# Will this change to a Trainium2 kernel pass its check?

The kernel runs 3 model parts in a row (pe, gru, lumina) on the 8 cores of one Trainium2 chip. It is written with Tile and Bass and kept as a source tree under src/, which a build step joins into one file. The check builds it, runs it in the instruction-level simulator with the race detector on, and compares the outputs with a reference. The source before the change passes.

## The change

~~~diff
--- a/src/common/consts.py
+++ b/src/common/consts.py
@@ -2,10 +2,7 @@
 import ml_dtypes
 from src.common.names import ALU, BF, F32, P
 ROWS = (
-    ("k_ident", 0, (P, P), BF, "start", "end"),
-    ("k_turn", 256, (P, P), BF, "start", "end"),
-    ("k_head", 512, (P, P), BF, "start", "end"),
-    ("k_ones", 768, (P, P), BF, "start", "end"),
+    ("k_mats", 0, (P, 4, P), BF, "start", "end"),
     ("k_minus", 1024, (P, P), F32, "start", "end"),
     ("k_neghalf", 3200, (P, 1), F32, "start", "end"),
     ("k_eps", 3232, (P, 4), F32, "start", "end"),
@@ -17,12 +14,13 @@
         turn[i + 1, i], turn[i, i + 1] = -1.0, 1.0
     head[:64, :64] = head[64:, 64:] = 1.0 / 64
     return np.concatenate([ident, turn, head, np.ones((P, P))], axis=1).astype(ml_dtypes.bfloat16)
+def name_matrices(sb):
+    sb.k_ident, sb.k_turn, sb.k_head, sb.k_ones = (sb.k_mats[:, i] for i in range(4))
 def load(k, batch):
     nc, sb = k.nc, k.sb
     packed = nc.inline_tensor(tables(), name="const_tables")
     minus = nc.inline_tensor((-np.eye(P)).astype(np.float32), name="const_minus")
-    for i, t in enumerate((sb.k_ident, sb.k_turn, sb.k_head, sb.k_ones)):
-        batch.load(nc.scalar, t[:, :], packed[:, i * P : (i + 1) * P])
+    batch.load(nc.scalar, sb.k_mats[:, :, :].rearrange("p a b -> p (a b)"), packed[:, :])
     batch.load(nc.scalar, sb.k_minus[:, :], minus[:, :])
     nc.gpsimd.memset(sb.k_neghalf[:, :], -0.5)
     for i, eps in enumerate(EPS_COLS):
--- a/src/common/norm.py
+++ b/src/common/norm.py
@@ -10,7 +10,8 @@
     k.act.after(k.pe, mark)
     m = k.act.mark(nc.scalar.activation(out=ln, in_=k.sb.bank(bank)[:, 0:n], func=ACT.Ln, scale=1.0 / width, bias=eps))
     k.act.after(k.act, m)
-    return k.act.mark(nc.scalar.activation(out=rstd, in_=ln, func=ACT.Exp, scale=-0.5))
+    m = k.act.mark(nc.scalar.activation(out=rstd, in_=ln, func=ACT.Exp, scale=-0.5))
+    return m
 def feature_norm(k, x, x_mark, parts, c, sq, ln, rstd, chunks, n, width, eps, banks, out, gain, bias, free=None):
     nc, sb = k.nc, k.sb
     total = sums(k, parts, banks[0], n)
--- a/src/common/rope.py
+++ b/src/common/rope.py
@@ -22,14 +22,15 @@
     cos = sin = done = turned = None
 def rotate(k, raw, raw_mark, n, cos, sin, bank, bank_free, t1, t2, before, outs, adder):
     nc, sb, r = k.nc, k.sb, Turn()
+    r.adder = adder
     ps = sb.bank(bank)[:, 0:n]
     for line in (k.pe, k.pool):
         line.after(*raw_mark)
     k.pe.after(*bank_free)
     r.turned = k.pe.mark(nc.tensor.matmul(ps, lhsT=sb.k_turn[:, :], rhs=raw, start=True, stop=True))
     if before:
-        k.pool.after(adder, before.done)
-        k.dve.after(adder, before.done)
+        k.pool.after(before.adder, before.done)
+        k.dve.after(before.adder, before.done)
     r.cos = k.pool.mark(nc.gpsimd.tensor_mul(t1, raw, cos))
     k.dve.after(k.pe, r.turned)
     r.sin = k.dve.mark(nc.vector.tensor_mul(t2, ps, sin))
--- a/src/common/vectors.py
+++ b/src/common/vectors.py
@@ -1,30 +1,29 @@
 from src.common.names import ALU, BF, F32, P
-EARLY = (("pe_g_a", 8), ("pe_b_a", 8), ("pe_b_q", 1), ("pe_b_k", 1))
-LATE = (
+LIST = (
     ("pe_b_o", 8), ("pe_ls_a", 8), ("pe_g_m", 8), ("pe_b_m", 8), ("pe_b_down", 8), ("pe_ls_m", 8), ("pe_b_up", 32),
     ("lumina_b_mod", 9), ("lumina_cond", 12),
 )
 HEADS = (("lumina_gq", "lumina_g_qn", "lumina_g_qn"), ("lumina_gk", "lumina_g_kn", "lumina_g_kn"), ("lumina_gqk", "lumina_g_qn", "lumina_g_kn"))
 COL, _n = {}, 0
-for _name, _rows in (*EARLY, *LATE):
+for _name, _rows in LIST:
     COL[_name] = (_n, _rows)
     _n += _rows
 for _name, _a, _b in HEADS:
     COL[_name] = (_n, 1)
     _n += 1
-N_EARLY, N_ALL = sum(n for _, n in EARLY), _n
+N_ALL = _n
 ROWS = (
-    ("v_early", 1536, (32, P), BF, "start", "qkv"),
-    ("v_late", 1792, (P, P), BF, "start", "att"),
+    ("v_rows", 1792, (P, P), BF, "start", "att"),
     ("v_cols", 2048, (P, P), F32, "start", "end"),
     ("v_bols", 2560, (P, 8), F32, "start", "end"),
     ("v_bdls", 2592, (P, 8), F32, "start", "end"),
     ("v_ba", 2624, (P, 8), BF, "start", "end"),
+    ("v_ga", 1536, (P, 8), BF, "start", "end"),
+    ("v_gaf", 1568, (P, 8), F32, "start", "end"),
     ("v_cqk", 2656, (P, 2), F32, "start", "end"),
-    ("v_bv", 2688, (1, P), BF, "start", "end"),
-    ("v_st", 2976, (P, 3, 2, 6), F32, "start", "end"),
-    ("v_mv", 3136, (P, 3, 2), F32, "start", "end"),
-    ("v_rs", 3168, (P, 3), F32, "start", "end"),
+    ("v_st", 1600, (P, 3, 2, 6), F32, "start", "end"),
+    ("v_mv", 1760, (P, 3, 2), F32, "start", "end"),
+    ("v_rs", 3840, (P, 3), F32, "start", "end"),
 )
 def col(k, name, i=0, count=1):
     at, rows = COL[name]
@@ -34,37 +33,28 @@
     flat = ap[:, :].flatten() if len(ap.shape) == 2 else ap[:]
     return flat.rearrange("(r p) -> r p", p=P)
 def load_early(k, batch):
-    at = 0
-    for name, n in EARLY:
-        batch.load(k.nc.sync, k.sb.v_early[at : at + n, :], rows_of(k.ins[name]))
-        at += n
-    batch.load(k.nc.sync, k.sb.v_bv[:, :], k.ins["pe_b_v"][:].rearrange("(r p) -> r p", r=1))
+    sb, ins, engine = k.sb, k.ins, k.nc.scalar
+    batch.load(engine, sb.v_ga[:, :], ins["pe_g_a"][:].rearrange("(p c) -> p c", c=8))
+    batch.load(engine, sb.v_ba[:, :], ins["pe_b_a"][:].rearrange("(p c) -> p c", c=8))
+    for i, name in enumerate(("pe_b_q", "pe_b_k", "pe_b_v")):
+        batch.load(engine, sb.v_bqkv[:, i], ins[name][:].rearrange("(r p) -> r p", r=1))
 def load_late(k, batch):
-    ins, engine = k.ins, k.nc.gpsimd
-    for name, n in LATE:
-        at = COL[name][0] - N_EARLY
-        batch.load(engine, k.sb.v_late[at : at + n, :], rows_of(ins[name]))
+    ins, engine = k.ins, k.nc.sync
+    for name, n in LIST:
+        batch.load(engine, k.sb.v_rows[COL[name][0] : COL[name][0] + n, :], rows_of(ins[name]))
     for name, a, b in HEADS:
-        at = COL[name][0] - N_EARLY
+        at = COL[name][0]
         for i, src in enumerate((a, b)):
-            batch.load(engine, k.sb.v_late[at : at + 1, 64 * i : 64 * i + 64], ins[src][:].rearrange("(r p) -> r p", r=1))
-def turn_early(k, batch, bank):
+            batch.load(engine, k.sb.v_rows[at : at + 1, 64 * i : 64 * i + 64], ins[src][:].rearrange("(r p) -> r p", r=1))
+def turn(k, batch, bank, free):
     nc, sb = k.nc, k.sb
-    ps = sb.bank_bf(bank)[:, 0:N_EARLY]
-    batch.done(k.pe)
-    m = k.pe.mark(nc.tensor.transpose(ps, sb.v_early[0:N_EARLY, :], sb.k_ident[0:N_EARLY, 0:N_EARLY]))
-    k.dve.after(k.pe, m)
-    nc.vector.tensor_copy(sb.v_ba[:, :], ps[:, 8:16])
-    return k.dve.mark(nc.vector.tensor_copy(sb.v_cols[:, 0:N_EARLY], ps))
-def turn_late(k, batch, bank, free):
-    nc, sb = k.nc, k.sb
-    n = N_ALL - N_EARLY
+    n = N_ALL
     ps = sb.bank_bf(bank)[:, 0:n]
     batch.done(k.pe)
     k.pe.after(*free)
-    m = k.pe.mark(nc.tensor.transpose(ps, sb.v_late[0:n, :], sb.k_ident[0:n, 0:n]))
+    m = k.pe.mark(nc.tensor.transpose(ps, sb.v_rows[0:n, :], sb.k_ident[0:n, 0:n]))
     k.dve.after(k.pe, m)
-    m = k.dve.mark(nc.vector.tensor_copy(sb.v_cols[:, N_EARLY:N_ALL], ps))
+    m = k.dve.mark(nc.vector.tensor_copy(sb.v_cols[:, 0:n], ps))
     k.dve.after(k.dve, m)
     nc.vector.tensor_mul(sb.v_bols[:, :], col(k, "pe_b_o", 0, 8), col(k, "pe_ls_a", 0, 8))
     return k.dve.mark(nc.vector.tensor_mul(sb.v_bdls[:, :], col(k, "pe_b_down", 0, 8), col(k, "pe_ls_m", 0, 8)))
--- a/src/main.py
+++ b/src/main.py
@@ -18,6 +18,7 @@
         self.stream, self.x = Stream(tc, self.sp), Exchange(tc, nc)
         self.up_done = {}
         self.sb = Arena(tc.nc, [*consts.ROWS, *vectors.ROWS, *pe_plan.ROWS, *gru_plan.ROWS, *lumina_plan.ROWS])
+        consts.name_matrices(self.sb)
 def input_shard_spec():
     by_column = (None, EIGHT)
     by_row = (EIGHT, None)
--- a/src/pe/attention.py
+++ b/src/pe/attention.py
@@ -12,9 +12,9 @@
     _, _, t0, n, _, _ = CHUNKS[j]
     tiles = n // P
     def unit(h, t, i):
-        q = sb.pe_qa[0:64, h, t0 + t * P : t0 + (t + 1) * P]
+        q = sb.pe_qa[:, h, t0 + t * P : t0 + (t + 1) * P]
         k0, width = PIECES[i]
-        softmax.max_unit(k, s.max_ring, q, sb.pe_ka[0:64, h], k0, width, sb.pe_m2[:, j % 2, h * 4 + t, i : i + 1])
+        softmax.max_unit(k, s.max_ring, q, sb.pe_ka[:, h], k0, width, sb.pe_m2[:, j % 2, h * 4 + t, i : i + 1])
     def finish():
         k.dve.after(*s.max_ring.read[s.max_ring.count - 1])
         for h in range(2):
@@ -34,7 +34,7 @@
             t, h = units[i]
             k.pe.after(k.act, s.rows[j, h])
             free = (k.pe, s.weighed.get((j - 1, t, h)))
-            scored[i] = softmax.score_unit(k, s.score_ring, sb.pe_qa[0:65, h, t0 : t0 + n], sb.pe_ka[0:65, h, t * P : (t + 1) * P], n, SCALE, probs[h][:, t, 0:n], free)
+            scored[i] = softmax.score_unit(k, s.score_ring, sb.pe_qa[:, h, t0 : t0 + n], sb.pe_ka[:, h, t * P : (t + 1) * P], n, SCALE, probs[h][:, t, 0:n], free)
         if beside:
             beside.pop(0)()
         if i >= 2:
@@ -56,10 +56,14 @@
         s.divided[j, h] = k.dve.mark(nc.vector.tensor_mul(sb.pe_mix[mine, :, own : own + each], src, rec))
     k.pool.after(k.dve, s.divided[j, 1])
     k.x.scatter(f"mix{j}", sb.pe_mixall[:, :, own : own + each], sb.pe_mix[:, :, own : own + each])
-def run(k, p, x_mark):
+def run(k, p):
     s = State()
-    k.pe.after(k.pool, p.turns[len(CHUNKS) - 1, 1].done)
-    k.pe.after(k.dve, x_mark)
+    last = len(CHUNKS) - 1
+    for i in range(len(CHUNKS)):
+        for which in range(2):
+            k.pe.after(p.turns[i, which].adder, p.turns[i, which].done)
+    k.pe.after(k.dve, p.values[last])
+    k.nc.scalar.preload_act_table_set("natural_log_exp_and_others")
     for unit in max_units(k, s, 0):
         unit()
     for j in range(len(CHUNKS)):
--- a/src/pe/first.py
+++ b/src/pe/first.py
@@ -1,39 +1,46 @@
-from src.common import rope, vectors
-from src.pe import load, norm, project
+from src.common import rope
+from src.pe import norm, project
 from src.pe.config import CHUNKS, TILES, columns
+LAST = {3: 0, 7: 1, 9: 2}
+def blank(k):
+    nc, sb = k.nc, k.sb
+    nc.vector.memset(sb.pe_va[:, :, 64:192], 1.0)
+    nc.vector.memset(sb.pe_qa[64:128, :, :], 0.0)
+    m = k.dve.mark(nc.vector.memset(sb.pe_ka[64:128, :, :], 0.0))
+    k.dve.after(k.dve, m)
+    return k.dve.mark(nc.vector.memset(sb.pe_ka[64:65, :, :], 1.0))
 def run(k, loads):
-    nc, sb = k.nc, k.sb
+    sb = k.sb
     n, p = norm.Norm(), project.Chunks()
-    nc.vector.memset(sb.pe_va[:, :, 64:192], 1.0)
-    ones = k.dve.mark(nc.vector.memset(sb.pe_ka[64:65, :, :], 1.0))
+    blank(k)
     loads.consts.done(k.pe)
-    cols = vectors.turn_early(k, loads.early, 0)
     norm.stats(k, n, 0, loads.x[0])
-    scaled, bias = project.fold(k, loads.qkv, cols)
     norm.rows(k, n, 0)
     norm.stats(k, n, 1, loads.x[1])
+    norm.rows(k, n, 1)
+    norm.scale(k, n, 0)
     norm.turn(k, n, 0, (0, 1))
-    norm.rows(k, n, 1)
-    loads.angles.done(k.pool)
-    jobs = [(sb.pe_angn[:, i, c[0] : c[0] + c[1]], columns(out, c)) for c in CHUNKS for i, out in enumerate((sb.pe_cosT, sb.pe_sinT))]
-    tables = rope.tables(k, jobs, sb.pe_angx, (4, 5))
+    scaled, bias = project.fold(k, loads.qkv, loads.early)
     marks = {}
-    for t in range(2, TILES + 3):
+    for t in range(2, TILES + 4):
         if t < TILES:
             norm.stats(k, n, t, loads.x[t])
+            norm.rows(k, n, t)
         if t - 1 < TILES:
+            norm.scale(k, n, t - 1)
             norm.turn(k, n, t - 1, (0, 1))
-        if t < TILES:
-            norm.rows(k, n, t)
-        if t - 3 in (3, 7, 9):
-            i = (3, 7, 9).index(t - 3)
-            project.turn(k, p, i, CHUNKS[i], tables)
+        if t == 3:
+            loads.angles.done(k.pool)
+            jobs = [(sb.pe_angn[:, i, c[0] : c[0] + c[1]], columns(out, c)) for c in CHUNKS for i, out in enumerate((sb.pe_cosT, sb.pe_sinT))]
+            tables = rope.tables(k, jobs, sb.pe_angx, (4, 5))
+        i = LAST.get(t - 3)
+        if i is not None:
+            project.turn(k, p, i, CHUNKS[i], tables, k.dve if i == 2 else k.pool)
             project.values(k, p, i, CHUNKS[i], marks[i][2], bias)
-        if t - 1 in (3, 7, 9):
-            i = (3, 7, 9).index(t - 1)
-            ready = [(k.act, n.copied[t - 1]), (k.dve, scaled)]
-            marks[i] = project.products(k, p, i, CHUNKS[i], ready)
+        i = LAST.get(t - 1)
+        if i is not None:
+            marks[i] = project.products(k, p, i, CHUNKS[i], [(k.act, n.copied[t - 1]), (k.dve, scaled)])
             project.raw(k, p, i, CHUNKS[i][3], marks[i])
-    k.norms, k.ones = n, ones
+    k.norms = n
     return p
 
--- a/src/pe/layer.py
+++ b/src/pe/layer.py
@@ -12,12 +12,12 @@
         self.x = [Batch(tc, f"x{t}") for t in range(TILES)]
 def start(k):
     loads = Loads(k)
-    vectors.load_early(k, loads.early)
     load.x_tiles(k, loads.x)
+    vectors.load_late(k, loads.late)
     consts.load(k, loads.consts)
     load.projection_weights(k, loads.qkv)
+    vectors.load_early(k, loads.early)
     load.angles(k, loads.angles)
-    vectors.load_late(k, loads.late)
     return loads
 def run(k):
     nc, sb = k.nc, k.sb
@@ -26,13 +26,14 @@
     for key, out, in_ in (*load.output_weights(k), *load.up_weights(k), *load.down_weights(k)[:5]):
         k.stream.push(key, out, in_)
     projected = first.run(k, loads)
-    k.sp.after(k.pool, projected.turns[2, 1].done)
+    for which in range(2):
+        k.sp.after(projected.turns[2, which].adder, projected.turns[2, which].done)
     load.own_rows(k, loads.own)
     for key, out, in_ in load.down_weights(k)[5:]:
-        k.stream.push(key, out, in_, [(k.pool, k.norms.rows[TILES - 1])])
-    late = vectors.turn_late(k, loads.late, 0, (k.act, k.norms.copied[8]))
-    x_mark = output.own_transposed(k, loads.own, (0, 1), ((k.dve, late), (k.act, k.norms.copied[9])))
-    s = attention.run(k, projected, x_mark)
+        k.stream.push(key, out, in_, [(k.dve, k.norms.rows[TILES - 1])])
+    s = attention.run(k, projected)
+    cols = vectors.turn(k, loads.late, 0, s.max_ring.read[s.max_ring.count - 2])
+    x_mark = output.own_transposed(k, loads.own, (2, 3), (s.max_ring.read[s.max_ring.count - 1],) * 2)
     h2 = output.run(k, x_mark, s)
     act, x2_mark = mlp.up(k, h2)
     gru_layer.prefetch(k)
--- a/src/pe/load.py
+++ b/src/pe/load.py
@@ -15,7 +15,7 @@
     batch.load(nc.sync, sb.pe_xo[0:32, 1], mine[0:1, 8:10].squeeze(0))
 def projection_weights(k, batch):
     for i, name in enumerate(("pe_w_q", "pe_w_k", "pe_w_v")):
-        batch.load(k.nc.scalar, k.sb.w_qkv[:, :, i * 128 : (i + 1) * 128], k.ins[name][:, :].rearrange("(k p) n -> p k n", p=128))
+        batch.load(k.nc.scalar, k.sb.w_qkv[:, i], k.ins[name][:, :].rearrange("(p k) n -> p k n", k=8))
 def output_weights(k):
     src = k.ins["pe_w_o"][:, :].rearrange("(k p) n -> p k n", p=128)
     return [(f"w_o{i}", k.sb.w_o[:, 4 * i : 4 * i + 4], src[:, 4 * i : 4 * i + 4]) for i in range(2)]
--- a/src/pe/norm.py
+++ b/src/pe/norm.py
@@ -3,12 +3,11 @@
 from src.pe.config import CHUNKS, EPS, KC
 class Norm:
     def __init__(self):
-        self.stats, self.rows, self.turned, self.copied = {}, {}, {}, {}
+        self.stats, self.roots, self.rows, self.turned, self.copied = {}, {}, {}, {}, {}
 def stats(k, s, t, x_batch):
     nc, sb, slot = k.nc, k.sb, t % 3
     x = sb.pe_x[:, t]
     x_batch.done(k.dve)
-    k.dve.after(k.pool, s.rows.get(t - 3))
     nc.vector.bn_stats(sb.v_st[:, slot, 0], x[:, 0:512])
     m = k.dve.mark(nc.vector.bn_stats(sb.v_st[:, slot, 1], x[:, 512:1024]))
     k.dve.after(k.dve, m)
@@ -18,18 +17,22 @@
     rs = sb.v_rs[:, slot : slot + 1]
     k.pool.after(k.dve, s.stats[t])
     k.pool.chain(nc.gpsimd.tensor_scalar_add(rs, sb.v_mv[:, slot, 1:2], EPS))
-    k.pool.chain(consts.inverse_root(k, rs, 1))
-    k.pool.after(k.pe, s.turned.get(t - 2))
-    s.rows[t] = k.pool.mark(
-        nc.gpsimd.tensor_scalar(out=sb.pe_hn[:, t % 2], in0=sb.pe_x[:, t], scalar1=sb.v_mv[:, slot, 0:1], scalar2=rs, op0=ALU.subtract, op1=ALU.mult)
+    s.roots[t] = k.pool.mark(consts.inverse_root(k, rs, 1))
+def scale(k, s, t):
+    nc, sb, slot = k.nc, k.sb, t % 3
+    k.dve.after(k.pool, s.roots[t])
+    k.dve.after(k.dve, s.stats[t])
+    k.dve.after(k.pe, s.turned.get(t - 2))
+    s.rows[t] = k.dve.mark(
+        nc.vector.tensor_scalar(out=sb.pe_hn[:, t % 2], in0=sb.pe_x[:, t], scalar1=sb.v_mv[:, slot, 0:1], scalar2=sb.v_rs[:, slot : slot + 1], op0=ALU.subtract, op1=ALU.mult)
     )
 def turn(k, s, t, banks):
     nc, sb, bank = k.nc, k.sb, banks[t % 2]
     ps = sb.bank_bf(bank).rearrange("p (k t) -> p k t", k=KC)
-    k.pe.after(k.pool, s.rows[t])
+    k.pe.after(k.dve, s.rows[t])
     k.pe.after(k.act, s.copied.get(t - 2))
     for c in range(KC):
-        inst = nc.tensor.transpose(ps[:, c], sb.pe_hn[:, t % 2, c * P : (c + 1) * P], sb.k_ident[:, :])
+        inst = nc.tensor.transpose(ps[:, c], sb.pe_hn[:, t % 2, c:1024:KC], sb.k_ident[:, :])
     s.turned[t] = k.pe.mark(inst)
     first, blocks, at, n, _, _ = CHUNKS[min(t // 4, 2)]
     dst = sb.pe_hT[:, :, at : at + n].rearrange("p k (c i b) -> p k i c b", c=8, i=blocks)[:, :, t - first]
--- a/src/pe/plan.py
+++ b/src/pe/plan.py
@@ -3,7 +3,7 @@
 X_TILES = W_DN + 45056
 DN_HEAD = 20
 ROWS = (
-    ("w_qkv", W_QKV, (P, 8, 384), BF, "start", "qkv"),
+    ("w_qkv", W_QKV, (P, 3, 8, P), BF, "start", "qkv"),
     ("w_o", W_O, (P, 8, 1024), BF, "start", "wo"),
     ("w_up", W_UP, (P, 8, 8, 512), BF, "start", "up"),
     ("w_dn", W_DN, (P, DN_HEAD, 1024), BF, "start", "down"),
@@ -21,6 +21,7 @@
     ("pe_cosT", A0 + 44544, (P, 1280), BF, "start", "qkv"),
     ("pe_sinT", A0 + 47104, (P, 1280), BF, "start", "qkv"),
     ("pe_mixall", A0 + 49664, (P, 8, 160), BF, "start", "wo"),
+    ("v_bqkv", A0 + 53504, (1, 3, P), BF, "start", "qkv"),
     ("pe_angn", A0 + 52224, (P, 2, 10, 32), BF, "start", "qkv"),
     ("pe_angx", W_DN + 43008, (P, 8, 2, 32, 2), BF, "start", "qkv"),
     ("pe_PT0", A0, (P, 10, 512), BF, "att", "att"),
--- a/src/pe/project.py
+++ b/src/pe/project.py
@@ -1,28 +1,30 @@
-from src.common import rope, vectors
+from src.common import rope
 from src.common.names import ACT, ALU, P
 from src.pe.config import CHUNKS, KC
 BANK_Q, BANK_K, BANKS_TURN, BANKS_V = 2, 3, (4, 5), (6, 7)
-def fold(k, weights, cols):
+def fold(k, weights, early):
     nc, sb = k.nc, k.sb
     weights.done(k.pe)
-    k.pe.after(k.dve, cols)
+    early.done(k.pe)
     ps, pv = sb.bank(BANK_Q), sb.bank(BANK_K)[:, 0:P]
     for i in range(2):
         for c in range(KC):
-            inst = nc.tensor.matmul(ps[:, i : i + 1], lhsT=sb.w_qkv[:, c, i * P : (i + 1) * P], rhs=sb.v_ba[:, c : c + 1], start=(c == 0), stop=(c == KC - 1))
+            nc.tensor.matmul(ps[:, i : i + 1], lhsT=sb.w_qkv[:, i, c], rhs=sb.v_ba[:, c : c + 1], start=(c == 0), stop=False)
+        inst = nc.tensor.matmul(ps[:, i : i + 1], lhsT=sb.v_bqkv[:, i], rhs=sb.k_ones[0:1, 0:1], start=False, stop=True)
     qk = k.pe.mark(inst)
     for c in range(KC):
-        nc.tensor.matmul(pv, lhsT=sb.v_ba[:, c : c + 1].broadcast_to([P, P]), rhs=sb.w_qkv[:, c, 256:384], start=(c == 0), stop=False)
-    v = k.pe.mark(nc.tensor.matmul(pv, lhsT=sb.k_ones[0:1, :], rhs=sb.v_bv[:, :], start=False, stop=True))
+        nc.tensor.matmul(pv, lhsT=sb.v_ba[:, c : c + 1].broadcast_to([P, P]), rhs=sb.w_qkv[:, 2, c], start=(c == 0), stop=False)
+    v = k.pe.mark(nc.tensor.matmul(pv, lhsT=sb.k_ones[0:1, :], rhs=sb.v_bqkv[:, 2], start=False, stop=True))
+    early.done(k.dve)
+    gains = k.dve.mark(nc.vector.tensor_copy(sb.v_gaf[:, :], sb.v_ga[:, :]))
     k.dve.after(k.pe, qk)
-    at = vectors.COL["pe_b_q"][0]
-    nc.vector.tensor_add(sb.v_cqk[:, :], ps[:, 0:2], sb.v_cols[:, at : at + 2])
+    nc.vector.tensor_copy(sb.v_cqk[:, :], ps[:, 0:2])
     k.act.after(k.pe, v)
     bias = k.act.mark(nc.scalar.copy(sb.pe_cvb[:, :], pv))
     k.dve.after(k.pe, v)
-    k.dve.after(k.dve, cols)
+    k.dve.after(k.dve, gains)
     for c in range(KC):
-        inst = nc.vector.tensor_scalar_mul(sb.w_qkv[:, c], sb.w_qkv[:, c], vectors.col(k, "pe_g_a", c))
+        inst = nc.vector.tensor_scalar_mul(sb.w_qkv[:, :, c], sb.w_qkv[:, :, c], sb.v_gaf[:, c : c + 1])
     return k.dve.mark(inst), bias
 class Chunks:
     def __init__(self):
@@ -37,14 +39,14 @@
         ps = sb.bank(bank)[:, 0:n]
         k.pe.after(k.act, s.raw.get((i - 1, which)))
         for c in range(KC):
-            inst = nc.tensor.matmul(ps, lhsT=sb.w_qkv[:, c, which * P : (which + 1) * P], rhs=sb.pe_hT[:, c, t0 : t0 + n], start=(c == 0), stop=(c == KC - 1))
+            inst = nc.tensor.matmul(ps, lhsT=sb.w_qkv[:, which, c], rhs=sb.pe_hT[:, c, t0 : t0 + n], start=(c == 0), stop=(c == KC - 1))
         marks.append(k.pe.mark(inst))
     ps = sb.bank(BANKS_V[i % 2])[:, 0:n]
     k.pe.after(k.dve, s.values.get(i - 2))
     for t in range(n // P):
         for c in range(KC):
             at = t0 + t * P
-            inst = nc.tensor.matmul(ps[:, t * P : (t + 1) * P], lhsT=sb.pe_hT[:, c, at : at + P], rhs=sb.w_qkv[:, c, 256:384], start=(c == 0), stop=(c == KC - 1))
+            inst = nc.tensor.matmul(ps[:, t * P : (t + 1) * P], lhsT=sb.pe_hT[:, c, at : at + P], rhs=sb.w_qkv[:, 2, c], start=(c == 0), stop=(c == KC - 1))
     marks.append(k.pe.mark(inst))
     return marks
 def raw(k, s, i, n, marks):
@@ -56,7 +58,7 @@
         s.raw[i, which] = k.act.mark(
             k.nc.scalar.activation(out=k.sb.pe_qb[:, which, 0:n], in_=k.sb.bank(bank)[:, 0:n], func=ACT.Identity, bias=k.sb.v_cqk[:, which : which + 1], scale=1.0)
         )
-def turn(k, s, i, chunk, tables):
+def turn(k, s, i, chunk, tables, adder):
     sb = k.sb
     _, _, t0, n, _, _ = chunk
     cols = slice(t0, t0 + n)
@@ -67,7 +69,7 @@
         before = s.turns.get((i - 1, which))
         s.turns[i, which] = rope.rotate(
             k, sb.pe_qb[:, which, 0:n], (k.act, s.raw[i, which]), n, sb.pe_cosT[:, cols], sb.pe_sinT[:, cols], BANKS_TURN[which],
-            (k.dve, before.sin if before else None), sb.pe_t1[:, which, 0:n], sb.pe_t2[:, which, 0:n], before, outs, k.pool,
+            (k.dve, before.sin if before else None), sb.pe_t1[:, which, 0:n], sb.pe_t2[:, which, 0:n], before, outs, adder,
         )
 def values(k, s, i, chunk, mark, bias):
     nc, sb = k.nc, k.sb
--- a/src/schedule.py
+++ b/src/schedule.py
@@ -9,7 +9,6 @@
         y, (wide, narrow), small = pe.run(k)
         y0.send(k, 0, 128, sb.pe_y0n[:, 0], (k.act, wide))
         y0.send(k, 128, 32, sb.pe_y0n[0:32, 1], (k.dve, narrow))
-        k.x.departed(k.pool, k.x.sent)
     with k.tc.tile_critical(name="gru_lumina"):
         lumina.prefetch_late(k)
         beside = lumina.Beside(k)
~~~

## Review

The diff moves own_transposed behind attention.run, drops the x_mark argument of attention.run, moves several v_ tiles to new offsets and removes departed in src/schedule.py. Which lines of src/ define or use own_transposed, x_mark, max_ring, departed, pe_xo, v_cols, v_bols and vectors.col, and so may depend on the new order?

~~~text
$ grep -rnE 'own_transposed|x_mark|max_ring|departed|pe_xo|v_cols|v_bols|v_bdls|col\(k|\.ones\b|norms\.' src
src/pe/first.py:37:    k.norms, k.ones = n, ones
src/pe/output.py:6:def own_transposed(k, batch, banks, free):
src/pe/output.py:14:            nc.tensor.transpose(ps[:, i, 0:P], sb.pe_xo[:, 0, c * P : (c + 1) * P], sb.k_ident[:, :])
src/pe/output.py:15:            inst = nc.tensor.transpose(ps[:, i, P:OWN], sb.pe_xo[0:32, 1, c * P : (c + 1) * P], sb.k_ident[0:32, 0:32])
src/pe/output.py:19:def run(k, x_mark, attention):
src/pe/output.py:21:    bias = sb.v_bols[:, :].unsqueeze(2).broadcast_to([P, KC, OWN])
src/pe/output.py:22:    k.dve.after(k.dve, x_mark)
src/pe/output.py:30:    for line, mark in (attention.max_ring.read[u] for u in range(attention.max_ring.count - 2, attention.max_ring.count)):
src/pe/output.py:41:            nc.vector.scalar_tensor_tensor(out=sb.pe_x2[:, m], in0=ps, scalar=vectors.col(k, "pe_ls_a", m), in1=sb.pe_x2[:, m], op0=ALU.mult, op1=ALU.add)
src/pe/output.py:48:        sb.k_eps[:, 0:1], BANKS_NORM, sb.pe_h2[:, :, :], lambda i: vectors.col(k, "pe_g_m", i), lambda i: vectors.col(k, "pe_b_m", i),
src/pe/layer.py:32:        k.stream.push(key, out, in_, [(k.pool, k.norms.rows[TILES - 1])])
src/pe/layer.py:33:    late = vectors.turn_late(k, loads.late, 0, (k.act, k.norms.copied[8]))
src/pe/layer.py:34:    x_mark = output.own_transposed(k, loads.own, (0, 1), ((k.dve, late), (k.act, k.norms.copied[9])))
src/pe/layer.py:35:    s = attention.run(k, projected, x_mark)
src/pe/layer.py:36:    h2 = output.run(k, x_mark, s)
src/pe/mlp.py:20:        act[j] = k.act.mark(nc.scalar.activation(out=sb.pe_hid[:, j], in_=ps, func=ACT.Gelu_apprx_tanh, bias=vectors.col(k, "pe_b_up", j), scale=1.0))
src/pe/mlp.py:23:    bias = sb.v_bdls[:, :].unsqueeze(2).broadcast_to([P, KC, OWN])
src/pe/mlp.py:43:            nc.vector.scalar_tensor_tensor(out=sb.pe_y0[:, m], in0=ps, scalar=vectors.col(k, "pe_ls_m", m), in1=sb.pe_x2[:, m], op0=ALU.mult, op1=ALU.add)
src/pe/mlp.py:57:        k.x.departed(line, k.x.sent)
src/pe/project.py:19:    nc.vector.tensor_add(sb.v_cqk[:, :], ps[:, 0:2], sb.v_cols[:, at : at + 2])
src/pe/project.py:25:        inst = nc.vector.tensor_scalar_mul(sb.w_qkv[:, c], sb.w_qkv[:, c], vectors.col(k, "pe_g_a", c))
src/pe/plan.py:33:    ("pe_xo", A0 + 44544, (P, 2, 1024), BF, "att", "att"),
src/pe/attention.py:8:        self.max_ring, self.score_ring = softmax.Pass(BANKS_MAX), softmax.Pass(BANKS_SCORE)
src/pe/attention.py:17:        softmax.max_unit(k, s.max_ring, q, sb.pe_ka[0:64, h], k0, width, sb.pe_m2[:, j % 2, h * 4 + t, i : i + 1])
src/pe/attention.py:19:        k.dve.after(*s.max_ring.read[s.max_ring.count - 1])
src/pe/attention.py:23:            s.rows[j, h] = softmax.max_rows(k, m, mark, tiles, s.max_ring, sb.pe_qa[64:65, h, t0 : t0 + n])
src/pe/attention.py:59:def run(k, p, x_mark):
src/pe/attention.py:62:    k.pe.after(k.dve, x_mark)
src/pe/load.py:14:    batch.load(nc.sync, sb.pe_xo[:, 0], mine[0:1, 0:8].squeeze(0))
src/pe/load.py:15:    batch.load(nc.sync, sb.pe_xo[0:32, 1], mine[0:1, 8:10].squeeze(0))
src/schedule.py:12:        k.x.departed(k.pool, k.x.sent)
src/schedule.py:19:        k.x.departed(k.pool, k.x.sent)
src/common/norm.py:14:def feature_norm(k, x, x_mark, parts, c, sq, ln, rstd, chunks, n, width, eps, banks, out, gain, bias, free=None):
src/common/norm.py:19:    k.dve.after(k.dve, x_mark)
src/common/consts.py:19:    return np.concatenate([ident, turn, head, np.ones((P, P))], axis=1).astype(ml_dtypes.bfloat16)
src/common/vectors.py:19:    ("v_cols", 2048, (P, P), F32, "start", "end"),
src/common/vectors.py:20:    ("v_bols", 2560, (P, 8), F32, "start", "end"),
src/common/vectors.py:21:    ("v_bdls", 2592, (P, 8), F32, "start", "end"),
src/common/vectors.py:29:def col(k, name, i=0, count=1):
src/common/vectors.py:32:    return k.sb.v_cols[:, at + i : at + i + count]
(51 lines in all)
~~~

The grep listed the sites: own_transposed and run stand in src/pe/output.py, run reads v_bols and waits attention.max_ring.read marks, departed stands, among the lines printed, at src/schedule.py:12 and 19 and at src/pe/mlp.py:57. From own_transposed in the diff: which banks and tiles does output.py write, and what does it wait for?

~~~text
$ cat -n src/pe/output.py | sed -n '1,60p'
1	from src.common import norm, vectors
2	from src.common.names import ALU, P
3	from src.pe.config import EPS, KC, OWN, WIDTH
4	BANKS = (0, 1, 2, 3)
5	BANKS_NORM = (4, 5)
6	def own_transposed(k, batch, banks, free):
7	    nc, sb = k.nc, k.sb
8	    batch.done(k.pe)
9	    for half in range(2):
10	        ps = sb.bank_bf(banks[half])[:, 0 : 4 * OWN].rearrange("p (k t) -> p k t", k=4)
11	        k.pe.after(*free[half])
12	        for i in range(4):
13	            c = 4 * half + i
14	            nc.tensor.transpose(ps[:, i, 0:P], sb.pe_xo[:, 0, c * P : (c + 1) * P], sb.k_ident[:, :])
15	            inst = nc.tensor.transpose(ps[:, i, P:OWN], sb.pe_xo[0:32, 1, c * P : (c + 1) * P], sb.k_ident[0:32, 0:32])
16	        k.dve.after(k.pe, k.pe.mark(inst))
17	        mark = k.dve.mark(nc.vector.tensor_copy(sb.pe_xT[:, 4 * half : 4 * half + 4], ps))
18	    return mark
19	def run(k, x_mark, attention):
20	    nc, sb = k.nc, k.sb
21	    bias = sb.v_bols[:, :].unsqueeze(2).broadcast_to([P, KC, OWN])
22	    k.dve.after(k.dve, x_mark)
23	    for h in range(2):
24	        k.dve.after(k.pe, attention.weighed[2, 9, h])
25	    added = k.dve.mark(nc.vector.tensor_tensor(out=sb.pe_x2[:, :, :], in0=sb.pe_xT[:, :, :], in1=bias, op=ALU.add))
26	    for j in range(3):
27	        k.x.arrived(k.pe, f"mix{j}")
28	    for i in range(2):
29	        k.stream.wait(k.pe, f"w_o{i}")
30	    for line, mark in (attention.max_ring.read[u] for u in range(attention.max_ring.count - 2, attention.max_ring.count)):
31	        k.pe.after(line, mark)
32	    read, parts = {}, []
33	    for m in range(KC):
34	        ps = sb.bank(BANKS[m % 4])[:, 0:OWN]
35	        k.pe.after(k.dve, read.get(m - 4))
36	        for r in range(KC):
37	            inst = nc.tensor.matmul(ps, lhsT=sb.w_o[:, r, m * P : (m + 1) * P], rhs=sb.pe_mixall[:, r], start=(r == 0), stop=(r == KC - 1))
38	        k.dve.after(k.pe, k.pe.mark(inst))
39	        k.dve.after(k.dve, added)
40	        read[m] = k.dve.mark(
41	            nc.vector.scalar_tensor_tensor(out=sb.pe_x2[:, m], in0=ps, scalar=vectors.col(k, "pe_ls_a", m), in1=sb.pe_x2[:, m], op0=ALU.mult, op1=ALU.add)
42	        )
43	        k.act.after(k.dve, read[m])
44	        parts.append((sb.pe_x2b[:, m], k.act, k.act.mark(nc.scalar.copy(sb.pe_x2b[:, m], sb.pe_x2[:, m]))))
45	    k.wo_done = k.pe.n
46	    return norm.feature_norm(
47	        k, sb.pe_x2[:, :, :], read[KC - 1], parts, sb.pe_c[:, :, :], sb.pe_sq[:, :, :], sb.pe_rstd[:, 1], sb.pe_rstd[:, 0], KC, OWN, WIDTH,
48	        sb.k_eps[:, 0:1], BANKS_NORM, sb.pe_h2[:, :, :], lambda i: vectors.col(k, "pe_g_m", i), lambda i: vectors.col(k, "pe_b_m", i),
49	    )
~~~

Output.py showed own_transposed filling banks[half] on PE, DVE copying to pe_xT, and run writing BANKS (0, 1, 2, 3) on PE with lines 26-36 naming arrivals, w_o and two max_ring marks, not x_mark. Hazard A: output matmuls against DVE copies of banks 0, 2, 3. Hazard B: moved tiles sharing bytes. Hazard C: removed departed. Which spans do the tiles of pe/plan.py hold?

~~~text
$ cat -n src/pe/plan.py | sed -n '1,64p'
1	from src.common.names import BF, F32, P
2	W_QKV, W_O, W_UP, W_DN, A0 = 4096, 10240, 26624, 92160, 157696
3	X_TILES = W_DN + 45056
4	DN_HEAD = 20
5	ROWS = (
6	    ("w_qkv", W_QKV, (P, 8, 384), BF, "start", "qkv"),
7	    ("w_o", W_O, (P, 8, 1024), BF, "start", "wo"),
8	    ("w_up", W_UP, (P, 8, 8, 512), BF, "start", "up"),
9	    ("w_dn", W_DN, (P, DN_HEAD, 1024), BF, "start", "down"),
10	    ("w_dn_tail", W_DN + DN_HEAD * 2048, (P, 32 - DN_HEAD, 1024), BF, "att", "down"),
11	    ("pe_x", X_TILES, (P, 10, 1024), BF, "start", "qkv"),
12	    ("pe_hT", A0, (P, 8, 1280), BF, "start", "qkv"),
13	    ("pe_hn", A0 + 20480, (P, 2, 1024), BF, "start", "qkv"),
14	    ("pe_qb", A0 + 24576, (P, 2, 512), BF, "start", "qkv"),
15	    ("pe_t1", A0 + 26624, (P, 2, 512), BF, "start", "qkv"),
16	    ("pe_t2", W_DN + 40960, (P, 2, 512), BF, "start", "qkv"),
17	    ("pe_cvb", A0 + 28672, (P, P), F32, "start", "qkv"),
18	    ("pe_qa", A0 + 29184, (P, 2, 1280), BF, "start", "att"),
19	    ("pe_ka", A0 + 34304, (P, 2, 1280), BF, "start", "att"),
20	    ("pe_va", A0 + 39424, (P, 10, 256), BF, "start", "att"),
21	    ("pe_cosT", A0 + 44544, (P, 1280), BF, "start", "qkv"),
22	    ("pe_sinT", A0 + 47104, (P, 1280), BF, "start", "qkv"),
23	    ("pe_mixall", A0 + 49664, (P, 8, 160), BF, "start", "wo"),
24	    ("pe_angn", A0 + 52224, (P, 2, 10, 32), BF, "start", "qkv"),
25	    ("pe_angx", W_DN + 43008, (P, 8, 2, 32, 2), BF, "start", "qkv"),
26	    ("pe_PT0", A0, (P, 10, 512), BF, "att", "att"),
27	    ("pe_PT1", A0 + 10240, (P, 10, 512), BF, "att", "att"),
28	    ("pe_m2", A0 + 20480, (P, 2, 8, 2), F32, "att", "att"),
29	    ("pe_m1", A0 + 20608, (P, 2, 8), F32, "att", "att"),
30	    ("pe_ln", A0 + 20672, (P, 512), F32, "att", "att"),
31	    ("pe_rl", A0 + 22720, (P, 512), F32, "att", "att"),
32	    ("pe_mix", A0 + 24768, (P, 8, 160), BF, "att", "wo"),
33	    ("pe_xo", A0 + 44544, (P, 2, 1024), BF, "att", "att"),
34	    ("pe_xT", A0 + 52224, (P, 8, 160), BF, "att", "wo"),
35	    ("pe_x2", A0, (P, 8, 160), F32, "wo", "down"),
36	    ("pe_x2b", A0 + 5120, (P, 8, 160), BF, "wo", "wo"),
37	    ("pe_c", A0 + 7680, (P, 8, 160), F32, "wo", "wo"),
38	    ("pe_sq", A0 + 12800, (P, 8, 160), BF, "wo", "wo"),
39	    ("pe_h2", A0 + 15360, (P, 8, 160), BF, "wo", "up"),
40	    ("pe_rstd", A0 + 17920, (P, 2, 160), F32, "wo", "wo"),
41	    ("pe_hid", A0 + 29184, (P, 32, 160), BF, "up", "down"),
42	    ("pe_y0", A0 + 19200, (P, 8, 160), BF, "down", "gru_out"),
43	    ("pe_y0n", A0 + 21760, (P, 2, 1024), BF, "down", "gru"),
44	)
~~~

Hazard A also depends on what attention.run leaves last on PE and DVE, since the diff puts vectors.turn and own_transposed behind it. In src/pe/attention.py, which marks do PE and DVE wait for, which banks are BANKS_MAX, and where does the DVE division of the last chunk stand before the scatter of mix2?

~~~text
$ cat -n src/pe/attention.py | sed -n '1,75p'
1	from src.common import softmax
2	from src.common.names import AXIS, P
3	from src.pe.config import CHUNKS, SCALE, TILES
4	PIECES = ((0, 640), (640, 640))
5	BANKS_MAX, BANKS_SCORE, BANKS_OUT = (0, 2), (4, 5), (6, 7)
6	class State:
7	    def __init__(self):
8	        self.max_ring, self.score_ring = softmax.Pass(BANKS_MAX), softmax.Pass(BANKS_SCORE)
9	        self.rows, self.max_done, self.weighed, self.divided = {}, {}, {}, {}
10	def max_units(k, s, j):
11	    sb, nc = k.sb, k.nc
12	    _, _, t0, n, _, _ = CHUNKS[j]
13	    tiles = n // P
14	    def unit(h, t, i):
15	        q = sb.pe_qa[0:64, h, t0 + t * P : t0 + (t + 1) * P]
16	        k0, width = PIECES[i]
17	        softmax.max_unit(k, s.max_ring, q, sb.pe_ka[0:64, h], k0, width, sb.pe_m2[:, j % 2, h * 4 + t, i : i + 1])
18	    def finish():
19	        k.dve.after(*s.max_ring.read[s.max_ring.count - 1])
20	        for h in range(2):
21	            m = sb.pe_m1[:, j % 2, 4 * h : 4 * h + tiles]
22	            mark = k.dve.mark(nc.vector.reduce_max(out=m, in_=sb.pe_m2[:, j % 2, 4 * h : 4 * h + tiles], axis=AXIS.X))
23	            s.rows[j, h] = softmax.max_rows(k, m, mark, tiles, s.max_ring, sb.pe_qa[64:65, h, t0 : t0 + n])
24	    units = [lambda h=h, t=t, i=i: unit(h, t, i) for h in range(2) for t in range(tiles) for i in range(2)]
25	    return units + [finish]
26	def weigh(k, s, j, beside):
27	    sb, nc = k.sb, k.nc
28	    _, _, t0, n, each, own = CHUNKS[j]
29	    probs = (sb.pe_PT0, sb.pe_PT1)
30	    units = [(t, h) for t in range(TILES) for h in range(2)]
31	    scored, beside = {}, list(beside)
32	    for i in range(len(units) + 2):
33	        if i < len(units):
34	            t, h = units[i]
35	            k.pe.after(k.act, s.rows[j, h])
36	            free = (k.pe, s.weighed.get((j - 1, t, h)))
37	            scored[i] = softmax.score_unit(k, s.score_ring, sb.pe_qa[0:65, h, t0 : t0 + n], sb.pe_ka[0:65, h, t * P : (t + 1) * P], n, SCALE, probs[h][:, t, 0:n], free)
38	        if beside:
39	            beside.pop(0)()
40	        if i >= 2:
41	            t, h = units[i - 2]
42	            if t == 0:
43	                k.pe.after(k.dve, s.divided.get((j - 1, h)))
44	            s.weighed[j, t, h] = softmax.value_unit(k, sb.bank(BANKS_OUT[h])[:, 0:n], sb.pe_va[:, t, h * P : h * P + P], probs[h][:, t, 0:n], scored[i - 2], t == 0, t == TILES - 1)
45	    for rest in beside:
46	        rest()
47	    last = TILES - 1
48	    outs = [(BANKS_OUT[h], s.weighed[j, last, h], h == 1) for h in range(2)]
49	    inverse = softmax.inverse_sums(k, outs, n, sb.pe_ln, sb.pe_rl, (k.dve, s.divided.get((j - 1, 1))))
50	    k.dve.after(k.act, inverse)
51	    for h in range(2):
52	        mine = slice(64 * h, 64 * h + 64)
53	        k.dve.after(k.pe, s.weighed[j, last, h])
54	        src = sb.bank(BANKS_OUT[h])[mine, 0:n].rearrange("p (c w) -> p c w", w=each)
55	        rec = sb.pe_rl[mine, 0:n].rearrange("p (c w) -> p c w", w=each)
56	        s.divided[j, h] = k.dve.mark(nc.vector.tensor_mul(sb.pe_mix[mine, :, own : own + each], src, rec))
57	    k.pool.after(k.dve, s.divided[j, 1])
58	    k.x.scatter(f"mix{j}", sb.pe_mixall[:, :, own : own + each], sb.pe_mix[:, :, own : own + each])
59	def run(k, p, x_mark):
60	    s = State()
61	    k.pe.after(k.pool, p.turns[len(CHUNKS) - 1, 1].done)
62	    k.pe.after(k.dve, x_mark)
63	    for unit in max_units(k, s, 0):
64	        unit()
65	    for j in range(len(CHUNKS)):
66	        weigh(k, s, j, max_units(k, s, j + 1) if j + 1 < len(CHUNKS) else ())
67	    return s
~~~

Attention.py gave BANKS_MAX (0, 2), the last DVE work as divided, then the scatter of mix2; plan.py gave pe_xT at A0+52224 in phases att to wo, and v_bqkv of the diff lies in phases start to qkv. For hazard A: where are after, mark, chain, arrived, departed and done defined in src/?

~~~text
$ grep -rnE 'def (after|mark|chain|arrived|departed|done|wait|bank|bank_bf|max_unit|max_rows|score_unit|value_unit|scatter|send|inverse_sums|load|push|inverse_root)\b|^class |preload_act_table_set|\.ones\b' src
src/main.py:11:class Kern:
src/pe/first.py:37:    k.norms, k.ones = n, ones
src/pe/norm.py:4:class Norm:
src/pe/layer.py:7:class Loads:
src/pe/project.py:27:class Chunks:
src/pe/attention.py:6:class State:
src/gru/steps.py:5:class Steps:
src/common/arena.py:16:class Arena:
src/common/arena.py:26:    def bank(self, first, count=1):
src/common/arena.py:28:    def bank_bf(self, first, count=1):
src/common/lines.py:1:class Line:
src/common/lines.py:7:    def mark(self, inst):
src/common/lines.py:11:    def chain(self, inst):
src/common/lines.py:15:    def after(self, line, value):
src/common/lines.py:19:class Batch:
src/common/lines.py:22:    def load(self, engine, out, in_):
src/common/lines.py:26:    def done(self, line):
src/common/stream.py:2:class Stream:
src/common/stream.py:8:    def push(self, key, out, in_, free=()):
src/common/stream.py:17:    def wait(self, line, key):
src/common/results.py:2:class Rows:
src/common/results.py:6:    def send(self, k, at, n, src, ready):
src/common/results.py:11:    def arrived(self, k, line):
src/common/consts.py:19:    return np.concatenate([ident, turn, head, np.ones((P, P))], axis=1).astype(ml_dtypes.bfloat16)
src/common/consts.py:20:def load(k, batch):
src/common/consts.py:31:def inverse_root(k, x, n, rows=P):
src/common/rope.py:21:class Turn:
src/common/exchange.py:1:class Exchange:
src/common/exchange.py:6:    def send(self, key, dst, src, behind=None, **pattern):
src/common/exchange.py:16:    def scatter(self, key, dst, src, behind=None):
src/common/exchange.py:18:    def arrived(self, line, key):
src/common/exchange.py:23:    def departed(self, line, sent):
src/common/softmax.py:2:class Pass:
src/common/softmax.py:11:def max_unit(k, ring, q, keys, k0, n, out):
src/common/softmax.py:21:def max_rows(k, m, mark, count, ring, q_row):
src/common/softmax.py:32:def score_unit(k, ring, q, keys, n, scale, probs, probs_free):
src/common/softmax.py:41:def value_unit(k, out, values, probs, probs_mark, first, last):
src/common/softmax.py:44:def inverse_sums(k, outs, n, lns, recips, free):
src/build.py:43:class Module:
src/build.py:158:def load(name):
(42 lines in all)
~~~

The grep pointed to src/common/lines.py for after, mark, chain and done, and showed no line of src/ with preload_act_table_set, so the diff's use in attention.run is new there (hazard D: build refusal). For hazard A: does after wait for the named value alone, and does mark or done bring any further wait?

~~~text
$ cat -n src/common/lines.py | sed -n '1,40p'
1	class Line:
2	    def __init__(self, tc, engine, name):
3	        self.e, self.name = engine, name
4	        self.sem = tc.alloc_semaphore(f"line_{name}")
5	        self.n = 0
6	        self.seen = {}
7	    def mark(self, inst):
8	        inst.then_inc(self.sem, 1)
9	        self.n += 1
10	        return self.n
11	    def chain(self, inst):
12	        value = self.mark(inst)
13	        self.after(self, value)
14	        return value
15	    def after(self, line, value):
16	        if value and self.seen.get(line.name, 0) < value:
17	            self.e.wait_ge(line.sem, value)
18	            self.seen[line.name] = value
19	class Batch:
20	    def __init__(self, tc, name):
21	        self.name, self.sem, self.n = name, tc.alloc_semaphore(f"batch_{name}"), 0
22	    def load(self, engine, out, in_):
23	        engine.dma_start(out=out, in_=in_).then_inc(self.sem, 16)
24	        self.n += 16
25	        return self
26	    def done(self, line):
27	        if line.seen.get(self.name, 0) < self.n:
28	            line.e.wait_ge(self.sem, self.n)
29	            line.seen[self.name] = self.n
~~~

The lines.py result bears on all marks of the max ring, and attention.py passes s.max_ring to softmax.max_unit and softmax.max_rows. For hazard A in src/common/softmax.py: which ring entries are the last two, and which engine reads each?

~~~text
$ cat -n src/common/softmax.py | sed -n '1,60p'
1	from src.common.names import ACT, AXIS, P
2	class Pass:
3	    def __init__(self, banks):
4	        self.banks, self.count, self.written, self.read = banks, 0, {}, {}
5	    def take(self, k):
6	        u = self.count
7	        self.count += 1
8	        if u >= len(self.banks):
9	            k.pe.after(*self.read[u - len(self.banks)])
10	        return u, self.banks[u % len(self.banks)]
11	def max_unit(k, ring, q, keys, k0, n, out):
12	    nc = k.nc
13	    u, bank = ring.take(k)
14	    ps = k.sb.bank(bank, 2)
15	    for at in range(0, n, 512):
16	        m = min(512, n - at)
17	        inst = nc.tensor.matmul(ps[:, at : at + m], lhsT=q, rhs=keys[:, k0 + at : k0 + at + m], start=True, stop=True)
18	    ring.written[u] = k.pe.mark(inst)
19	    k.dve.after(k.pe, ring.written[u])
20	    ring.read[u] = (k.dve, k.dve.mark(nc.vector.reduce_max(out=out, in_=ps[:, 0:n], axis=AXIS.X)))
21	def max_rows(k, m, mark, count, ring, q_row):
22	    nc = k.nc
23	    u, bank = ring.take(k)
24	    ps = k.sb.bank(bank)[64:65, 0 : count * P]
25	    k.pe.after(k.dve, mark)
26	    for i in range(count):
27	        inst = nc.tensor.matmul(ps[:, i * P : (i + 1) * P], lhsT=m[:, i : i + 1], rhs=k.sb.k_minus[:, :], start=True, stop=True)
28	    ring.written[u] = k.pe.mark(inst)
29	    k.act.after(k.pe, ring.written[u])
30	    ring.read[u] = (k.act, k.act.mark(nc.scalar.copy(q_row, ps)))
31	    return ring.read[u][1]
32	def score_unit(k, ring, q, keys, n, scale, probs, probs_free):
33	    nc = k.nc
34	    u, bank = ring.take(k)
35	    ps = k.sb.bank(bank)[:, 0:n]
36	    ring.written[u] = k.pe.mark(nc.tensor.matmul(ps, lhsT=keys, rhs=q, start=True, stop=True))
37	    k.act.after(k.pe, ring.written[u])
38	    k.act.after(*probs_free)
39	    ring.read[u] = (k.act, k.act.mark(nc.scalar.activation(out=probs, in_=ps, func=ACT.Exp, scale=scale)))
40	    return ring.read[u][1]
41	def value_unit(k, out, values, probs, probs_mark, first, last):
42	    k.pe.after(k.act, probs_mark)
43	    return k.pe.mark(k.nc.tensor.matmul(out, lhsT=values, rhs=probs, start=first, stop=last))
44	def inverse_sums(k, outs, n, lns, recips, free):
45	    nc, sb = k.nc, k.sb
46	    k.act.after(*free)
47	    for bank, mark, odd in outs:
48	        mine, sums = (slice(64, 128), slice(0, 64)) if odd else (slice(0, 64), slice(64, 128))
49	        k.act.after(k.pe, mark)
50	        inst = nc.scalar.activation(out=lns[mine, 0:n], in_=sb.bank(bank)[sums, 0:n], func=ACT.Ln)
51	    rows = slice(0, 128) if len(outs) == 2 else mine
52	    k.act.after(k.act, k.act.mark(inst))
53	    return k.act.mark(nc.scalar.activation(out=recips[rows, 0:n], in_=lns[rows, 0:n], func=ACT.Exp, scale=-1.0))
~~~

The grep pointed to src/common/exchange.py for scatter, arrived and departed, which schedule.py calls at the line the diff removes (hazard C) and output.py calls before its matmuls (hazard A). What does arrived wait for, and what does departed wait for?

~~~text
$ cat -n src/common/exchange.py | sed -n '1,40p'
1	class Exchange:
2	    def __init__(self, tc, nc):
3	        self.tc, self.nc = tc, nc
4	        self.left, self.sent = tc.alloc_semaphore("exchange_left"), 0
5	        self.came = {}
6	    def send(self, key, dst, src, behind=None, **pattern):
7	        if behind:
8	            self.arrived(*behind)
9	        sem = self.tc.alloc_semaphore(f"came_{key}")
10	        self.nc.gpsimd.remote_dma_broadcast_einops(dst, src, sem, self.left, **pattern)
11	        self.sent += self.nc.gpsimd.remote_dma_broadcast_local_sem_inc
12	        self.came[key] = (sem, 16)
13	        return self.sent
14	    def gather(self, key, dst, src, behind=None):
15	        return self.send(key, dst, src, behind, repeat="R p f -> S p R f")
16	    def scatter(self, key, dst, src, behind=None):
17	        return self.send(key, dst, src, behind, rearrange="R p S f -> S p R f")
18	    def arrived(self, line, key):
19	        sem, value = self.came[key]
20	        if line.seen.get(key, 0) < value:
21	            line.e.wait_ge(sem, value)
22	            line.seen[key] = value
23	    def departed(self, line, sent):
24	        if line.seen.get("left", 0) < sent:
25	            line.e.wait_ge(self.left, sent)
26	            line.seen["left"] = sent
~~~

Lines.py, softmax.py and exchange.py showed that after waits for the named value alone, that the last two ring marks come from ACT in max_rows, and that arrived waits for a transfer. Hazard A looks open: PE gets no wait on the DVE copies. Where does lib/concourse state what the race detector compares, PSUM included, and whether preload_act_table_set exists (hazard D)?

~~~text
$ grep -rnE 'race_detect|RaceDetect|class .*Race|def .*race|vector_clock|happens.before|def preload_act_table_set' lib/concourse
(library or docs, not printed)
~~~

The grep pointed to lib/concourse/race_detector.pyi lines 41-54, which name race kinds including one for PSUM banks, and to open_sends.py line 221; within its 40 printed lines preload_act_table_set did not appear, so hazard D stays open. For hazard C: which sends, departures and critical sections does src/ hold, and which engine waits at src/pe/mlp.py:57?

~~~text
$ grep -rnE 'tile_critical|departed|\.sent|remote_dma|y0\.|for line in|k\.x\.(send|scatter|gather)|dma_start|def send|act_table' src
src/pe/mlp.py:55:    for line in (k.act, k.dve):
src/pe/mlp.py:57:        k.x.departed(line, k.x.sent)
src/pe/attention.py:58:    k.x.scatter(f"mix{j}", sb.pe_mixall[:, :, own : own + each], sb.pe_mix[:, :, own : own + each])
src/schedule.py:8:    with k.tc.tile_critical(name="pe"):
src/schedule.py:10:        y0.send(k, 0, 128, sb.pe_y0n[:, 0], (k.act, wide))
src/schedule.py:11:        y0.send(k, 128, 32, sb.pe_y0n[0:32, 1], (k.dve, narrow))
src/schedule.py:12:        k.x.departed(k.pool, k.x.sent)
src/schedule.py:13:    with k.tc.tile_critical(name="gru_lumina"):
src/schedule.py:19:        k.x.departed(k.pool, k.x.sent)
src/schedule.py:22:    y0.store(k, k.outs[0], 10, 0)
src/common/lines.py:23:        engine.dma_start(out=out, in_=in_).then_inc(self.sem, 16)
src/common/stream.py:14:        self.sp.e.dma_start(out=out, in_=in_).then_inc(self.sems[lane], 16)
src/common/results.py:6:    def send(self, k, at, n, src, ready):
src/common/results.py:9:        k.x.send(key, self.buf[:, at : at + n, :], src, repeat="R p f -> S R p f")
src/common/results.py:19:        k.nc.sync.dma_start(out=dst, in_=src)
src/common/rope.py:26:    for line in (k.pe, k.pool):
src/common/exchange.py:4:        self.left, self.sent = tc.alloc_semaphore("exchange_left"), 0
src/common/exchange.py:6:    def send(self, key, dst, src, behind=None, **pattern):
src/common/exchange.py:10:        self.nc.gpsimd.remote_dma_broadcast_einops(dst, src, sem, self.left, **pattern)
src/common/exchange.py:11:        self.sent += self.nc.gpsimd.remote_dma_broadcast_local_sem_inc
src/common/exchange.py:13:        return self.sent
src/common/exchange.py:23:    def departed(self, line, sent):
src/lumina/reduce.py:6:    k.x.departed(line, free)
src/lumina/reduce.py:11:    k.x.scatter(key, k.sb.l_recv[:, :, :], k.sb.l_send[:, :, :, :].rearrange("p s m t -> p s (m t)"), (k.pool, behind))
src/lumina/output.py:37:    k.x.gather("h2", sb.l_h2all[:, :, :, :].rearrange("p r c t -> p r (c t)"), sb.l_h2[:, :, :].rearrange("p c t -> p (c t)"), (k.pool, "att"))
src/lumina/layer.py:28:    return mlp.run(k, x2, sum_mark, k.x.sent)
src/lumina/mod.py:24:def send(k, mark):
src/lumina/mod.py:28:    k.x.gather("mod", sb.l_mod[:, :, :], sb.l_modown[:, :])
src/lumina/enter.py:34:    k.x.gather("nall", sb.l_nall[:, :, :, :].rearrange("p r c t -> p r (c t)"), sb.l_nT[:, :, :].rearrange("p c t -> p (c t)"), (k.pool, "mod"))
~~~

The grep over lib/concourse pointed to open_sends.py, a file about sends left open, and showed no definition of preload_act_table_set. Does the library define preload_act_table_set with the set name of the diff (hazard D), and where does open_sends refuse a remote send not yet waited for (hazard C)?

~~~text
$ grep -rnE 'def preload_act_table_set|"natural_log_exp_and_others"|^def .*(section|send)|raise .*[Ss]end|has not departed|still open|open send|left open|not waited' lib/concourse
(library or docs, not printed)
~~~

The grep pointed to lib/concourse/bass_core_rust.pyi line 488 and act_sets.py lines 205 and 530, which define preload_act_table_set and the set name, so hazard D has no missing name; and to open_sends.py lines 563 and 654, a message on resets while GpSimd has not waited for sends. For hazard C, the departed removed at src/schedule.py:12: what does that check refuse?

~~~text
$ cat -n lib/concourse/open_sends.py | sed -n '590,669p'
(library or docs, not printed)
~~~

Open_sends.py lines 649-660 showed the text of a refusal: a reset of the descriptor rings where a send that counts on a local_sem of its own may still be using them, GpSimd lacking a wait for that count on some path; those lines did not show whether a reset stands behind src/schedule.py:12, so hazard C stays open. Hazard A has no ordering wait in the lines read. What does the check report on the changed kernel?

## Verdict

1. The change moves the transposes of the vectors and of pe_xo behind attention.run. PE fills bank 0, then banks 2 and 3; DVE copies them to v_cols and pe_xT.
2. Before, attention.py:62 made PE wait for x_mark, the last of these DVE copies, ahead of its next use of the banks. The change deletes that wait.
3. output.py:4 and 33-37 write banks 0 to 3 on PE next. For m below 4, read.get(m - 4) is None, and lines.py:16 then emits no wait. Lines 26-31 wait for mix arrivals, w_o and the last two max_ring marks. softmax.py:30 makes those ACT marks from attention, and attention.py:56-58 scatters mix2 before the new copies are issued. Line 22 puts x_mark on DVE, not PE. Thus nothing read orders the matmuls for m = 0, 2, 3 behind the copies.
4. v_bqkv and pe_angn share bytes with pe_xT, but plan.py:34 puts pe_xT in phase att and they end in qkv. Neighbours of v_rs at 3840 were not read: open.
5. preload_act_table_set and its set name exist in lib; its effect was not read.
6. The removed departed at schedule.py:12 may meet the ring-reset refusal in open_sends.py: open, weighed lower.
7. The heaviest risk is step 3: a PSUM data race, likely reported even if transfer time hides it in the values.

Forecast: data race.

## The check

~~~text
tile_stack_pe_gru_lumina.py: 41 modules, 1559 lines
E   concourse.bass_interp.WorkerRaceCondition: Worker process crashed during simulation: 1 (exit code 1), 2 (exit code 1), 3 (exit code 1), 4 (exit code 1), 6 (exit code 1), 7 (exit code 1), 8 (exit code 1)
E   Worker 1 raised bass_rust.PsumBankConflict: PSUM bank conflict (core 0): PE WRITE(psum_banks) and the earlier DVE READ(psum_banks) both use PSUM bank 0, partitions 0-31, and nothing orders them: the earlier instruction is DVE instruction #123 and engine PE is only synchronized with DVE instructions through #122. Two engines may not access one 2048-byte PSUM bank within the same 32-partition quadrant at the same time, reads included and whether or not their bytes overlap (here partitions 0-127 on DVE and 0-127 on PE): the bank is one single-ported RAM per partition and the hardware does not arbitrate. On trn2 the NEFF runs to completion and NRT reports TRAINIUM_NC_ERROR_TYPE_PSUM_COLLISION (NRT_EXEC_COMPLETED_WITH_ERR, code 1004), a colliding read can return corrupted data and a colliding Activation or DVE write is mostly dropped; measured for every pairing of a PE write, an Activation read or write and a DVE read or write in one block, clean across quadrants and across banks. Order the two with a semaphore wait, or put them on different banks. (neuron-cc's scheduler fences such p
E   Prior Instruction I-1466 : DVE TensorCopy wait:S[line_pe]>=200 out=[dt.float32@timed_kernel/v_cols_106_set:[[128, 128], [1, 104]]] in=[dt.bfloat16@psum_banks_set:[[8192, 128], [1, 104]]]  update:S[line_dve]++1 layer=timed_kernel
E   Current Instruction I-1498 :  PE Matmult wait:S[stream_1]>=16 out=[dt.float32@psum_banks_set:[[4096, 128], [1, 160]]] in=[dt.bfloat16@timed_kernel/pe_mixall_133_set:[[1280, 128], [1, 160]], dt.bfloat16@timed_kernel/w_o_117_set:[[8192, 128], [1, 128]]] start_tensor_calc=True stop_tensor_calc=False tile_size=(128, 128) tile_position=(0, 0)  layer=timed_kernel
E   Prior READ AP: PhysicalAccessPattern(ap=[[8192, 128], [1, 104]], offset=0, dtype=dt.bfloat16, dynamic_ap_info=None, memref='psum_banks', memsetref='psum_banks_set', shape_register=None, bass_ap=None)
E   Current WRITE AP: PhysicalAccessPattern(ap=[[4096, 128], [1, 160]], offset=0, dtype=dt.float32, dynamic_ap_info=None, memref='psum_banks', memsetref='psum_banks_set', shape_register=None, bass_ap=None)
E   Prior Instruction Traceback:
E     File "test_sim_stack_pe_gru_lumina.py", line 1161, in test_tile_stack_pe_gru_lumina
E       _rtest()
E     File "test_sim_stack_pe_gru_lumina.py", line 867, in test_tile_stack_pe_gru_lumina
E       _ret = tile_stack_pe_gru_lumina_kernel(tc, ins, outs)
E     File "src/main.py:35, in tile_stack_pe_gru_lumina_kernel
E       schedule__run(k)
E     File "src/schedule.py:9, in schedule__run
E       y, (wide, narrow), small = pe_layer__run(k)
E     File "src/pe/layer.py:35, in pe_layer__run
E       cols = common_vectors__turn(k, loads.late, 0, s.max_ring.read[s.max_ring.count - 2])
E     File "src/common/vectors.py:57, in common_vectors__turn
E       m = k.dve.mark(nc.vector.tensor_copy(sb.v_cols[:, 0:n], ps))
E   Current Instruction Traceback:
E     File "test_sim_stack_pe_gru_lumina.py", line 1161, in test_tile_stack_pe_gru_lumina
E       _rtest()
E     File "test_sim_stack_pe_gru_lumina.py", line 867, in test_tile_stack_pe_gru_lumina
E       _ret = tile_stack_pe_gru_lumina_kernel(tc, ins, outs)
E     File "src/main.py:35, in tile_stack_pe_gru_lumina_kernel
E       schedule__run(k)
E     File "src/schedule.py:9, in schedule__run
E       y, (wide, narrow), small = pe_layer__run(k)
E     File "src/pe/layer.py:37, in pe_layer__run
E       h2 = pe_output__run(k, x_mark, s)
E     File "src/pe/output.py:37, in pe_output__run
E       inst = nc.tensor.matmul(ps, lhsT=sb.w_o[:, r, m * common_names__P : (m + 1) * common_names__P], rhs=sb.pe_mixall[:, r], start=(r == 0), stop=(r == pe_config__KC - 1))
E   (The other workers' errors are in this exception's `raised`, and on stderr.)
1 failed
~~~

## Finding the cause

The check answered with a PSUM bank 0 conflict between the DVE copy to v_cols and the PE matmul at src/pe/output.py:37, with PE synchronized through DVE instruction 122 and the copy being 123, which is hazard A. Does one PE wait for x_mark ahead of the matmuls of output.run clear this conflict on bank 0 and order banks 2 and 3?

The message names the DVE copy at src/common/vectors.py:57, which reads bank 0 into v_cols as DVE instruction 123, and the PE matmul at src/pe/output.py:37, which writes bank 0 while PE is synchronized with DVE through 122. Before the change, src/pe/attention.py:62 made PE wait for x_mark, and the vector transpose stood ahead of attention.run. The change moves vectors.turn and own_transposed behind attention.run and drops that wait. In output.run, lines 26 to 31 wait for arrivals, w_o and two earlier max_ring marks, and line 35 gives no wait for m below 4. So PE may write bank 0 during the copy; banks 2 and 3 are open in the same way toward the pe_xT copies. x_mark is the last of these DVE marks, so waiting for it covers the three copies.

~~~diff
--- a/src/pe/output.py
+++ b/src/pe/output.py
@@ -29,6 +29,7 @@
         k.stream.wait(k.pe, f"w_o{i}")
     for line, mark in (attention.max_ring.read[u] for u in range(attention.max_ring.count - 2, attention.max_ring.count)):
         k.pe.after(line, mark)
+    k.pe.after(k.dve, x_mark)
     read, parts = {}, []
     for m in range(KC):
         ps = sb.bank(BANKS[m % 4])[:, 0:OWN]
~~~

The conflict on bank 0 should go away, and banks 2 and 3 should be ordered by the same wait. The kernel likely passes; the removed departed in src/schedule.py, whose effect on later sends was not read, is the main remaining risk.

~~~text
tile_stack_pe_gru_lumina.py: 41 modules, 1560 lines
Relative error of output 0 in the simulator: 2.944e-03
Relative error of output 1 in the simulator: 3.910e-03
Relative error of output 2 in the simulator: 4.378e-03
1 passed
~~~

## Why

The change puts the transposes of the vectors (now vectors.turn) and own_transposed behind attention.run and deletes the PE wait on x_mark in src/pe/attention.py. The matmul at src/pe/output.py:37 could then write PSUM bank 0 while the DVE copy at src/common/vectors.py:57 still read it into v_cols. The first run reported a PsumBankConflict: the copy was DVE instruction 123, and PE was synchronized with DVE only through 122. With k.pe.after(k.dve, x_mark) added in output.run ahead of the matmuls, the check passed. That wait also covers the copies from banks 2 and 3 into pe_xT; the printed report names bank 0, so the runs do not isolate those two.

Here the check passed where PE waited for x_mark between the DVE copies and the output matmuls, and failed where that wait was absent.

Read before the verdict: src/pe/output.py:1-60, src/pe/plan.py:1-64, src/pe/attention.py:1-75, src/common/lines.py:1-40, src/common/softmax.py:1-60, src/common/exchange.py:1-40, lib/concourse/open_sends.py:590-669.
